# Will this change to a Trainium2 kernel pass its check?

The kernel runs 4 model parts in a row (eva02, gmlpl, whispd, pythia410) on the 8 cores of one Trainium2 chip. It is written with Tile and Bass and kept as a source tree under src/, which a build step joins into one file. The check builds it, runs it in the instruction-level simulator with the race detector on, and compares the outputs with a reference. The source before the change passes.

## The change

~~~diff
--- a/src/common/consts.py
+++ b/src/common/consts.py
@@ -12,6 +12,7 @@
         Buf("c.turn48", (96, 96), BF16, first, last),
         Buf("junk", (P, 1024), BF16, first, "e.qkv"),
         Buf("c.wide", (P, 512), BF16, first, last),
+        Buf("half", (64, 512), FP32, first, last),
         Buf("c.half", (P, 8), FP32, first, last),
     ]
 class Consts:
--- a/src/common/tokens.py
+++ b/src/common/tokens.py
@@ -9,12 +9,11 @@
         return nc.tensor.matmul(ps[base : base + own, at], lhsT, rhs[:, at], start=first, stop=last, tile_position=(0, base), skip_group_check=True)
     order = [(i, at) for at in cols for i in range(len(terms))] if halves_last else [(i, at) for i in range(len(terms)) for at in cols]
     return [one(i, at) for i, at in order][0]
-def added(kit, out, x, ps, own, tmp, cols):
-    for at in cols:
-        kit.nc.vector.tensor_tensor(out=tmp[:own, at], in0=x[:, at], in1=ps[:own, at], op=ALU.add)
-        kit.nc.vector.tensor_tensor(out=out[:, at], in0=tmp[:own, at], in1=ps[LOW : LOW + own, at], op=ALU.add)
-def scaled(kit, out, x, scale, ps, own, tmp, cols):
-    for at in cols:
-        kit.nc.vector.scalar_tensor_tensor(out=tmp[:own, at], in0=ps[:own, at], scalar=scale, in1=x[:, at], op0=ALU.mult, op1=ALU.add)
-        kit.nc.vector.scalar_tensor_tensor(out=out[:, at], in0=ps[LOW : LOW + own, at], scalar=scale, in1=tmp[:own, at], op0=ALU.mult, op1=ALU.add)
+def joined(kit, out, ps, own):
+    tmp = kit.arena.fresh("half")
+    kit.nc.scalar.copy(tmp[:own], ps[LOW : LOW + own])
+    kit.nc.vector.tensor_tensor(out=out, in0=ps[:own], in1=tmp[:own], op=ALU.add)
+def scaled(kit, out, x, scale, ps, own):
+    for half, to in ((ps[:own], x), (ps[LOW : LOW + own], out)):
+        kit.nc.vector.scalar_tensor_tensor(out=to, in0=half, scalar=scale, in1=x, op0=ALU.mult, op1=ALU.add)
 
--- a/src/common/vectors.py
+++ b/src/common/vectors.py
@@ -24,7 +24,7 @@
             kit.nc.gpsimd.tensor_copy(wide[:rows, at : at + n], raw[:rows, at : at + n])
             kit.vecs[f"{self.layer}.{name}"] = wide[:rows, at : at + n]
 class Rows:
-    WIDTH = 2816
+    WIDTH = 3200
     def __init__(self, layer, quarter, entries, start=0):
         self.layer, self.row, self.entries, self.at = layer, 32 * quarter, entries, {}
         width = start
--- a/src/common/warm.py
+++ b/src/common/warm.py
@@ -1,9 +1,9 @@
 from src.common.dims import FP32
-EACH = 0.4
-def idle(kit, us):
+EACH = 0.27
+def idle(kit, us, bank=7):
     n = int(us / EACH)
     if n > 0:
-        ps = kit.arena.bank(7, [128, 512], FP32, "warm")
+        ps = kit.arena.bank(bank, [128, 512], FP32, "warm")
         for i in range(n):
             kit.nc.tensor.matmul(ps[:], kit.consts.ones[:], kit.consts.wide[:], start=i == 0, stop=i == n - 1)
 
--- a/src/eva02/attend.py
+++ b/src/eva02/attend.py
@@ -9,12 +9,12 @@
     rings = {n: Ring(kit.arena, f"eva02.{n}.{x}", 3) for n in ("p", "pT")}
     units = [(t0, rows, h) for t0, rows in part.tiles for h in range(2)]
     ps, mx, soft, raw, flat, out = ({} for _ in range(6))
-    last = len(units) - 1
-    for u in range(-2, last + 3):
-        if u + 2 <= last:
-            ps[u + 2] = score(kit, scores, *units[u + 2])
-        if 0 <= u + 1 <= last:
-            mx[u + 1] = maximum(kit, ps[u + 1], units[u + 1][1])
+    last, ahead = len(units) - 1, part.banks[0][1] - 1
+    for u in range(-2, last + 4):
+        if 0 <= u + 2 * ahead <= last:
+            ps[u + 2 * ahead] = score(kit, scores, *units[u + 2 * ahead])
+        if 0 <= u + ahead <= last:
+            mx[u + ahead] = maximum(kit, ps[u + ahead], units[u + ahead][1])
         if 0 <= u <= last:
             soft[u] = weights(kit, rings["p"], ps.pop(u), mx.pop(u), units[u][1])
             raw[u] = turn(kit, turned, soft.pop(u), units[u][1])
@@ -25,6 +25,8 @@
             t0, rows, h = units[u - 2]
             out[t0] = out.get(t0) or outs.take([128, rows], FP32, "mix")
             weighted(kit, out[t0], flat.pop(u - 2), rows, h)
+        if 0 <= u - 3 <= last:
+            t0, rows, h = units[u - 3]
             if h == 1:
                 at = part.place(t0)
                 copy_out(kit, "act", kit.buf(f"eva02.mixT.{x}")[:, at : at + rows], out.pop(t0)[:])
--- a/src/eva02/boot.py
+++ b/src/eva02/boot.py
@@ -16,19 +16,15 @@
         for a, b in ((0, 512), (512, 128 * KT)):
             nc.tensor.matmul(ps[:, a:b], kit.consts.widen[:, i, :], flat[:, a:b], start=True, stop=True)
         nc.scalar.copy(kit.buf("eva02." + name)[:], ps[:, : 128 * KT])
-def fold(kit, names):
-    nc, wf = kit.nc, kit.buf("eva02.wf")
-    g, b = kit.vecs["eva02.first.g_a.16"], kit.vecs["eva02.first.b_a.16"]
-    ps = kit.arena.bank(6, [1, 3 * 128], FP32, "bias")
-    for name in names:
-        i, w = "qkv".index(name), kit.buf("eva02.w" + name)
-        for c in range(CH):
+def fold(kit, name, engine):
+    nc, wf, w, i = kit.nc, kit.buf("eva02.wf"), kit.buf("eva02.w" + name), "qkv".index(name)
+    g, b = kit.vecs["eva02.first.g_a" + (".16" if engine == "dve" else "")], kit.vecs["eva02.first.b_a.16"]
+    for c in range(CH):
+        if engine == "dve":
             nc.vector.tensor_scalar(out=wf[:, c, i, :], in0=w[:, c, :], scalar1=g[:, c : c + 1], scalar2=None, op0=ALU.mult)
-        here = slice(128 * i, 128 * i + 128)
-        chain(kit, ps[:, here], ((b[:, c : c + 1], w[:, c, :]) for c in range(CH)))
-        nc.vector.tensor_tensor(out=kit.buf("eva02.biases")[:, i, :], in0=ps[:, here], in1=kit.buf("eva02.bqkv")[:, i, :], op=ALU.add)
-def residuals(kit):
-    for part in PARTS:
-        xo, xb = (kit.buf(f"eva02.{n}.{part.name}") for n in ("xo", "xb"))
-        kit.nc.vector.tensor_tensor(out=xb[:], in0=xo[:], in1=kit.buf("eva02.bo")[: part.own, :], op=ALU.add)
+        else:
+            nc.scalar.mul(wf[:, c, i, :], w[:, c, :], g[:, c : c + 1])
+    ps = kit.arena.bank(6, [1, 128], FP32, "bias")
+    chain(kit, ps[:], ((b[:, c : c + 1], w[:, c, :]) for c in range(CH)))
+    nc.vector.tensor_tensor(out=kit.buf("eva02.biases")[:, i, :], in0=ps[:], in1=kit.buf("eva02.bqkv")[:, i, :], op=ALU.add)
 
--- a/src/eva02/down.py
+++ b/src/eva02/down.py
@@ -6,10 +6,10 @@
 def run(kit, part, bank, gram_bank, wait):
     nc, x, own = kit.nc, part.name, part.own
     w = [kit.buf(f"eva02.wdown#{i}") for i in range(6)]
-    x1, y = kit.buf(f"eva02.xb.{x}"), kit.buf(f"eva02.y.{x}")
+    x1, y = kit.buf(f"eva02.x1.{x}"), kit.buf(f"eva02.y.{x}")
     gains = kit.vecs["eva02.g_hid.16"].rearrange("p (r t) -> p r t", t=HT)
     yield Wait(wait)
-    ps, gram = kit.arena.bank(bank, [128, D], FP32, "down"), kit.arena.bank(gram_bank, [own, own + 1], FP32, "gram")
+    ps, gram = [kit.arena.bank(bank + i, [128, 512], FP32, "down") for i in range(2)], kit.arena.bank(gram_bank, [own, own + 1], FP32, "gram")
     for t in range(HT):
         raw, hg = kit.buf(f"eva02.hidall.{x}#{t}"), kit.buf(f"eva02.hg.{x}#{t}")
         nc.vector.tensor_tensor(out=hg[:], in0=raw[:, :, :own], in1=gains[:, :, t].unsqueeze(2).to_broadcast([HP, CORES, own]), op=ALU.mult)
@@ -21,15 +21,12 @@
             mv = statistics(kit, gram, own)
             pre(kit, x1, mv, own)
         terms = [(hg[:, r, :], w[2 * t + r // 4][:, r % 4, :], t == 0 and r < 2, t == HT - 1 and r >= CORES - 2) for r in range(CORES)]
-        for r in range(0, CORES, 4):
-            if t < HT - 1:
-                tokens.products(kit, ps, own, HALVES, terms[r : r + 4])
-                yield Work(1.1)
-        if t == HT - 1:
-            for half in HALVES:
-                tokens.products(kit, ps, own, (half,), terms)
-                yield Work(1.1)
-    tokens.scaled(kit, y[:], x1[:], mv[:, 1:2], ps, own, x1, HALVES)
+        order = [(r, i) for r in range(0, CORES, 4) for i in range(2)] if t < HT - 1 else [(r, i) for i in range(2) for r in range(0, CORES, 4)]
+        for r, i in order:
+            tokens.products(kit, ps[i], own, (slice(0, 512),), [(a, w[:, HALVES[i]], f, l) for a, w, f, l in terms[r : r + 4]])
+            yield Work(0.55)
+    for i, at in enumerate(HALVES):
+        tokens.scaled(kit, y[:, at], x1[:, at], mv[:, 1:2], ps[i], own)
 def statistics(kit, gram, own):
     nc = kit.nc
     mv, junk = kit.small.tile([own, 4], FP32, name="hid_mv"), kit.small.tile([own, own], FP32, name="hid_junk")
--- a/src/eva02/load.py
+++ b/src/eva02/load.py
@@ -18,7 +18,6 @@
     for part in PARTS:
         xo = kit.buf(f"eva02.xo.{part.name}")
         load(sp, [f"eva02.xo.{part.name}"], [(xo[row : row + n, :], ins["eva02_x"][bass.ds(kit.pid * n + t0, n), :]) for t0, n, row in part.pieces])
-    load(sp, ["eva02.bo"], [(kit.buf("eva02.bo")[:], ins["eva02_b_o"].rearrange("(o n) -> o n", o=1).to_broadcast([64, D]))])
     load(sp, ["eva02.cols"], COLS.moves(kit))
 def stream(kit):
     def whole(name, src):
@@ -27,6 +26,8 @@
     whole("eva02.wo", ins["eva02_w_o"].rearrange("(k p) n -> p k n", p=128))
     for key in ("gate", "up"):
         whole("eva02.w" + key, ins[f"eva02_w_{key}"].rearrange("(p c) n -> p c n", c=CH))
+    src = ins["eva02_w_down"].rearrange("(k p) n -> p k n", p=HP)
+    whole("eva02.wslice", src[:, :, bass.ds(kit.pid * 128, 128)])
     src = ins["eva02_w_down"].rearrange("(r t p) n -> p t r n", t=HT, p=HP)
     for k in range(2 * HT):
         whole(f"eva02.wdown#{k}", src[:, k // 2, 4 * (k % 2) : 4 * (k % 2) + 4, :])
--- a/src/eva02/mix.py
+++ b/src/eva02/mix.py
@@ -3,19 +3,28 @@
 from src.common.dims import CORES, FP32
 from src.common.interleave import Wait, Work
 from src.eva02.config import CH, D, EPS
+from src.eva02.plan import ROWS
 HALVES = (slice(0, 512), slice(512, D))
 def run(kit, part, bank, turn_bank, turns):
     x, own = part.name, part.own
-    mixall, wo, x1, n2, h2T = kit.buf(f"eva02.mixall.{x}"), kit.buf("eva02.wo"), *(kit.buf(f"eva02.{n}.{x}") for n in ("xb", "n2", "h2T"))
-    yield Wait(3.0)
-    ps = kit.arena.bank(bank, [128, D], FP32, "wo")
-    first = tokens.products(kit, ps, own, HALVES, ((mixall[:, r, :], wo[:, r, :], r < 2, r >= CORES - 2) for r in range(CORES)), halves_last=True)
-    kit.gate(f"e.mix.{x}", first)
-    yield Work(2.2)
-    tokens.added(kit, x1[:], x1[:], ps, own, x1, HALVES)
-    mv = norm.row_stats(kit, x1[:], own, D, EPS)
+    mixall, wo, x1, n2, h2T = kit.buf(f"eva02.mixall.{x}"), kit.buf("eva02.wo"), *(kit.buf(f"eva02.{n}.{x}") for n in ("x1", "n2", "h2T"))
+    ps = [kit.arena.bank(bank + i, [128, 512], FP32, "wo") for i in range(2)]
+    for i, at in enumerate(HALVES):
+        kit.nc.tensor.matmul(ps[i][:own], kit.consts.ident[:own, :own], kit.buf(f"eva02.xo.{x}")[:, at], start=True, stop=False, skip_group_check=True)
+        kit.nc.tensor.matmul(ps[i][:own], ROWS.ones(kit, own), kit.vecs["eva02.b_o"][:, at], start=False, stop=False, skip_group_check=True)
+    yield Work(1.1) if own < 64 else Wait(2.0)
+    for i, at in enumerate(HALVES):
+        terms = [(mixall[:, r, :], wo[:, r, at], r == 1, r >= CORES - 2) for r in range(CORES)]
+        first = tokens.products(kit, ps[i], own, (slice(0, 512),), terms)
+        kit.gate(f"e.mix.{x}", first)
+        yield Work(1.1)
+    stats = kit.small.tile([128, 2, 6], FP32, name="ln_stats")
+    for i, at in enumerate(HALVES):
+        tokens.joined(kit, x1[:, at], ps[i], own)
+        kit.nc.vector.bn_stats(out=stats[:own, i, :], in_=x1[:, at])
+    mv = norm.finish_stats(kit, stats[:own], own, EPS)
     norm.apply(kit, n2[:], x1[:], mv, own)
-    yield Wait(3.0)
+    yield Wait(2.5)
     norm.feature_major(kit, Banks(kit.arena, turn_bank, turns), n2[:], own, CH, lambda c: h2T[:, c, :], kit.vecs["eva02.g_m"], kit.vecs["eva02.b_m"])
     for i in range(2):
         kit.wires.gather(kit.buf(f"eva02.h2all{i}.{x}")[:], h2T[:, 4 * i : 4 * i + 4, :], "R p c j -> S p R c j")
--- a/src/eva02/plan.py
+++ b/src/eva02/plan.py
@@ -5,7 +5,7 @@
 LAST = {"b": "g.in", "r": "w.self"}
 FIRST = Columns("eva02.first", [(n, f"eva02_{n}", 128, CH, by_partition(CH)) for n in ("g_a", "b_a")], "boot", "e.qkv")
 COLS = Columns("eva02", [(n, f"eva02_{n}", 128, CH, by_partition(CH)) for n in ("g_m", "b_m")], "boot", "g.out")
-ROWS = Rows("eva02", 0, [("b_down", "eva02_b_down", D, as_row)])
+ROWS = Rows("eva02", 0, [(n, "eva02_" + n, D, as_row) for n in ("b_down", "b_o")])
 BLOCKS = [(f"eva02.{n}", f"eva02_{n}", HT, HP, plain) for n in ("b_gate", "b_up")] + [(f"eva02.{n}", f"eva02_{n}", HCH, HP, plain) for n in ("g_hid", "b_hid")]
 def bufs():
     one = [
@@ -22,9 +22,9 @@
         ("kT", (P, N), BF16, "e.qkv", "e.down"),
         ("v", (P, KT, P), BF16, "e.qkv", "e.down"),
         ("wo", (P, CORES, D), BF16, "e.attend", "g.in"),
-        ("bo", (64, D), BF16, "boot", "e.qkv"),
         *((f"w{n}", (P, CH, HT * HP), BF16, "e.attend", "g.gate") for n in ("gate", "up")),
         *((f"wdown#{k}", (HP, 4, D), BF16, "e.attend", "g.out") for k in range(2 * HT)),
+        ("wslice", (HP, HCH, P), BF16, "e.attend", "e.mlp"),
         ("own12", (2, P), FP32, "e.mix", "e.mlp"),
         ("two12", (2, 2, P), BF16, "e.mix", "e.mlp"),
         ("s1", (64, D), FP32, "e.mix", "g.out"),
@@ -38,8 +38,8 @@
         x, own, n, last = part.name, part.own, part.n, LAST[part.name]
         attend = ("e.attend", "e.attend" if x == "b" else "e.down")
         mine = [
-            ("xo", (own, D), BF16, "boot", "e.qkv"),
-            ("xb", (own, D), FP32, "boot", last),
+            ("xo", (own, D), BF16, "boot", "g.in"),
+            ("x1", (own, D), FP32, "e.mix", last),
             ("mixT", (P, n), BF16, "e.attend", "e.mix" if x == "b" else "g.in"),
             ("n2", (own, D), BF16, "e.mix", last),
             ("h2T", (P, CH, own), BF16, "e.mix", last),
--- a/src/eva02/qkv.py
+++ b/src/eva02/qkv.py
@@ -1,9 +1,11 @@
+from src.common import warm
 from src.common.arena import Banks, Ring
 from src.common.dims import ALU, FP32
 from src.common.interleave import Work
 from src.common.matmul import chain, copy_out
 from src.eva02 import boot, norm
 from src.eva02.config import CH, KT
+from src.eva02.plan import FIRST
 def run(kit):
     ns, banks, vbank = Ring(kit.arena, "eva02.n", 2), Banks(kit.arena, 0, 2), Banks(kit.arena, 6, 2)
     mv, ps = {}, {}
@@ -13,13 +15,18 @@
     def turn(i):
         ps[i] = norm.turn(kit, i, mv[i], ns, banks)
     stats(0, 1)
+    FIRST.widen(kit)
     stats(2)
     turn(0)
     stats(3, 4)
     turn(1)
     norm.leave(kit, 0, ps[0], "dve")
     boot.angles(kit)
-    boot.fold(kit, "kv")
+    warm.idle(kit, 1.2, 5)
+    boot.fold(kit, "v", "dve")
+    warm.idle(kit, 1.2, 5)
+    boot.fold(kit, "k", "dve")
+    warm.idle(kit, 0.6, 5)
     turn(2)
     norm.leave(kit, 1, ps[1], "dve")
     values(kit, vbank, 0)
@@ -30,7 +37,7 @@
     norm.leave(kit, 3, ps[3], "dve")
     rotate(kit, "k", 0, 256, k, 5)
     turn(4)
-    boot.fold(kit, "q")
+    boot.fold(kit, "q", "act")
     values(kit, vbank, 2)
     q = product(kit, "q", 128, 256, 2)
     norm.leave(kit, 4, ps[4], "act")
--- a/src/eva02/terms.py
+++ b/src/eva02/terms.py
@@ -1,20 +1,18 @@
-from concourse import bass
 from src.common.dims import ALU, FP32, P
 from src.common.interleave import Wait, Work
-from src.eva02.config import D, HCH, HT
+from src.eva02.config import D, HCH
 from src.vectors import BLOCKS
 HALVES = (slice(0, 512), slice(512, D))
 ROWS = 64
 def run(kit, bank, spread_bank):
     nc = kit.nc
-    w = [kit.buf(f"eva02.wdown#{i}") for i in range(6)]
+    w = kit.buf("eva02.wslice")
     own, two, every = (kit.buf("eva02." + n) for n in ("own12", "two12", "all12"))
     at = BLOCKS.at["eva02.g_hid"][0]
     gb = kit.buf("vec.cols16")[:112, at : at + 2 * HCH]
     ps = kit.arena.bank(bank, [2, P], FP32, "s12")
     for k in range(HCH):
-        r, t = k // HT, k % HT
-        nc.tensor.matmul(ps[:], gb[:, k::HCH], w[2 * t + r // 4][:, r % 4, bass.ds(kit.pid * P, P)], start=k == 0, stop=k == HCH - 1)
+        nc.tensor.matmul(ps[:], gb[:, k::HCH], w[:, k, :], start=k == 0, stop=k == HCH - 1)
     nc.vector.tensor_copy(two[:, 0, :], ps[:])
     nc.vector.tensor_tensor(out=own[:], in0=ps[:], in1=two[:, 0, :], op=ALU.subtract)
     nc.vector.tensor_copy(two[:, 1, :], own[:])
--- a/src/schedule.py
+++ b/src/schedule.py
@@ -2,7 +2,7 @@
 from src.common import arena, consts, exchange, results, warm
 from src.common.arena import Banks, Ring
 from src.common.dims import BF16, CORES
-from src.common.interleave import Fillers, marked
+from src.common.interleave import Filler, Fillers, marked
 from src.common.kit import Kit
 from src.common.stream import Stream
 from src.common.vectors import Rows
@@ -62,7 +62,7 @@
 def begin(kit):
     kit.consts = consts.Consts(kit)
     kit.consts.warm(kit)
-    warm.idle(kit, 5.0)
+    warm.idle(kit, 4.5)
     e_load.first(kit)
     w_load.memory(kit)
     kit.nc.gpsimd.memset(kit.buf("vec.rows")[:], 0.0)
@@ -85,7 +85,6 @@
     fill.chain(e_qkv.run(kit))
     e_boot.blanks(kit)
     e_plan.COLS.widen(kit)
-    e_boot.residuals(kit)
     fill.add("q", e_qkv.rest_of_q(kit))
     fill.add("turn", w_prep.turn_memory(kit, 6))
     fill.finish("q", "turn")
@@ -98,12 +97,11 @@
     fill.add("rest", *(marked(*item) for item in rest.items()))
     fill.chain(e_attend.run(kit, pb))
     enter(kit, "e.mix")
-    fill.chain(e_mix.run(kit, pb, 0, 2, 2))
-    kit.stream.pump("eva02.wdown#1", kit.gates["e.mix.b"])
+    fill.chain(e_mix.run(kit, pb, 0, 2, 2), lambda: kit.stream.pump("eva02.wdown#1", kit.gates["e.mix.b"]))
+    fill.queue[:0] = [Filler("terms", e_terms.run(kit, 6, 7))]
     enter(kit, "e.mlp")
-    fill.chain(e_mlp.run(kit, pb, Banks(kit.arena, 0, 4), 4.0), lambda: kit.stream.pump("gmlpl.wpos", kit.gates["e.mlp.b"]))
+    fill.chain(e_mlp.run(kit, pb, Banks(kit.arena, 0, 4), 4.5), lambda: kit.stream.pump("gmlpl.wpos", kit.gates["e.mlp.b"]))
     g_prep.lower(kit)
-    fill.add("terms", e_terms.run(kit, 6, 7))
     fill.add("spatial", g_prep.turn(kit, Banks(kit.arena, 6, 2)), g_prep.terms(kit, Banks(kit.arena, 6, 2)))
     fill.finish("terms")
     enter(kit, "e.down")
--- a/src/whispd/plan.py
+++ b/src/whispd/plan.py
@@ -10,7 +10,7 @@
     "w.mlp",
 )
 BLOCKS = [("whispd.b_up", "whispd_b_up", HT, 128, plain)]
-HEAD_ROWS = Rows("whispd", 0, [(n, "whispd_" + n, TRIO, as_row) for n in HEADS_OF], start=1152)
+HEAD_ROWS = Rows("whispd", 0, [(n, "whispd_" + n, TRIO, as_row) for n in HEADS_OF], start=2048)
 ROWS = Rows(
     "whispd",
     2,
~~~

## Review

The diff raises Rows.WIDTH from 2816 to 3200, adds b_o to the eva02 rows and moves the whispd HEAD_ROWS start from 1152 to 2048. This look, from the vectors.py hunk, asks how Rows assigns columns, which rows each instance occupies, and what ROWS.ones(kit, own) returns.

~~~text
$ cat -n src/common/vectors.py | sed -n '1,70p'
1	from src.common.arena import Buf
2	from src.common.dims import BF16, FP32
3	class Columns:
4	    def __init__(self, layer, entries, first, last):
5	        self.layer, self.entries, self.width, self.at = layer, entries, 0, {}
6	        for name, _, rows, n, _ in entries:
7	            self.at[name] = (rows, self.width, n)
8	            self.width += n
9	        self.first, self.last = first, last
10	    def plan(self):
11	        return [
12	            Buf(f"{self.layer}.cols", (128, self.width), BF16, self.first, self.last),
13	            Buf(f"{self.layer}.wide", (128, self.width), FP32, self.first, self.last),
14	        ]
15	    def moves(self, kit):
16	        tile = kit.buf(f"{self.layer}.cols")
17	        for name, key, _, _, how in self.entries:
18	            rows, at, n = self.at[name]
19	            kit.vecs[f"{self.layer}.{name}.16"] = tile[:rows, at : at + n]
20	            yield tile[:rows, at : at + n], how(kit, kit.ins[key])
21	    def widen(self, kit):
22	        raw, wide = kit.buf(f"{self.layer}.cols"), kit.buf(f"{self.layer}.wide")
23	        for name, (rows, at, n) in self.at.items():
24	            kit.nc.gpsimd.tensor_copy(wide[:rows, at : at + n], raw[:rows, at : at + n])
25	            kit.vecs[f"{self.layer}.{name}"] = wide[:rows, at : at + n]
26	class Rows:
27	    WIDTH = 2816
28	    def __init__(self, layer, quarter, entries, start=0):
29	        self.layer, self.row, self.entries, self.at = layer, 32 * quarter, entries, {}
30	        width = start
31	        for name, _, n, _ in entries:
32	            self.at[name] = (width, n)
33	            width += n
34	        assert width <= self.WIDTH
35	    @classmethod
36	    def plan(cls):
37	        return [Buf("rows", (97, cls.WIDTH), BF16, "boot", "p.out")]
38	    def moves(self, kit):
39	        tile = kit.buf("rows")
40	        for name, key, n, how in self.entries:
41	            at, _ = self.at[name]
42	            kit.vecs[f"{self.layer}.{name}"] = tile[self.row : self.row + 1, at : at + n]
43	            yield tile[self.row : self.row + 1, at : at + n], how(kit, kit.ins[key])
44	    def ones(self, kit, n):
45	        return kit.consts.ones[self.row : self.row + 1, :n]
46	class Blocks:
47	    def __init__(self, entries):
48	        self.entries, self.at, self.n = entries, {}, 0
49	        for name, _, blocks, rows, _ in entries:
50	            self.at[name] = (self.n, blocks, rows)
51	            self.n += blocks
52	        assert self.n <= 128
53	    def plan(self):
54	        return [
55	            Buf("vec.rows", (self.n, 128), BF16, "boot", "e.attend"),
56	            Buf("vec.cols16", (128, self.n), BF16, "e.attend", "g.out"),
57	            Buf("vec.cols", (128, self.n), FP32, "e.attend", "p.out"),
58	        ]
59	    def moves(self, kit):
60	        tile = kit.buf("vec.rows")
61	        for name, key, blocks, rows, how in self.entries:
62	            at, _, _ = self.at[name]
63	            yield tile[at : at + blocks, :rows], how(kit, kit.ins[key]).rearrange("(k p) -> k p", p=rows)
64	    def turn(self, kit, bank):
65	        ps = kit.arena.bank(bank, [128, self.n], BF16, "vec")
66	        narrow, wide = kit.buf("vec.cols16"), kit.buf("vec.cols")
67	        kit.nc.tensor.transpose(ps[:], kit.buf("vec.rows")[:], kit.consts.ident[: self.n, : self.n])
68	        kit.nc.vector.tensor_copy(wide[:], ps[:])
69	        kit.nc.vector.tensor_copy(narrow[:], ps[:])
70	        for name, (at, blocks, rows) in self.at.items():
~~~

Rows packs names consecutively from start in one shared tile, row 32 times quarter; both eva02 and whispd HEAD_ROWS use quarter 0, so eva02 b_o must end before column 2048. This look, from D, CH, PARTS and HCH in the diff, asks what sizes they have and what part.banks and pieces hold in src/eva02/config.py.

~~~text
$ cat -n src/eva02/config.py | sed -n '1,60p'
1	from dataclasses import dataclass
2	N, D, HEADS, HD = 640, 1024, 16, 64
3	HID = 2688
4	EPS = 1e-6
5	CH = 8
6	HT, HP = 3, 112
7	HCH = HID // HP
8	KT = N // 128
9	OWNER_ROWS = 64
10	@dataclass(frozen=True)
11	class Part:
12	    name: str
13	    own: int
14	    pieces: tuple
15	    tiles: tuple
16	    shared: bool
17	    banks: tuple
18	    @property
19	    def n(self):
20	        return 8 * self.own
21	    def place(self, token):
22	        at = 0
23	        for t0, n, _ in self.pieces:
24	            if t0 <= token < t0 + 8 * n:
25	                return at + token - t0
26	            at += 8 * n
27	        raise ValueError(token)
28	PART_B = Part(
29	    "b",
30	    64,
31	    ((128, 24, 0), (320, 40, 24)),
32	    ((128, 128), (256, 128), (384, 128), (512, 128)),
33	    True,
34	    ((0, 2, 2), (4, 2, 1), (6, 2, 1)),
35	)
36	PART_R = Part("r", 16, ((0, 16, 0),), ((0, 128),), False, ((4, 1, 2), (6, 1, 1), (7, 1, 1)))
37	PARTS = (PART_B, PART_R)
~~~

Sizes shown: D is 1024, so eva02 b_down spans 0 to 1024 and b_o 1024 to 2048; part b has own 64 and score banks (0,2,2), giving ahead 1, part r has (4,1,2), giving ahead 0. This look, from the plan.py hunks, asks the lifetimes of all12, two12, h2all, hidall and neighbours, and which buffers peers write.

~~~text
$ cat -n src/eva02/plan.py | sed -n '1,68p'
1	from src.common.arena import Buf, ring_bufs
2	from src.common.dims import BF16, CORES, FP32, P
3	from src.common.vectors import Columns, Rows, as_row, by_partition, plain
4	from src.eva02.config import CH, D, HCH, HP, HT, KT, N, PARTS
5	LAST = {"b": "g.in", "r": "w.self"}
6	FIRST = Columns("eva02.first", [(n, f"eva02_{n}", 128, CH, by_partition(CH)) for n in ("g_a", "b_a")], "boot", "e.qkv")
7	COLS = Columns("eva02", [(n, f"eva02_{n}", 128, CH, by_partition(CH)) for n in ("g_m", "b_m")], "boot", "g.out")
8	ROWS = Rows("eva02", 0, [("b_down", "eva02_b_down", D, as_row)])
9	BLOCKS = [(f"eva02.{n}", f"eva02_{n}", HT, HP, plain) for n in ("b_gate", "b_up")] + [(f"eva02.{n}", f"eva02_{n}", HCH, HP, plain) for n in ("g_hid", "b_hid")]
10	def bufs():
11	    one = [
12	        ("cs", (P, KT, 64), BF16, "boot", "e.qkv"),
13	        ("csT", (64, N), BF16, "boot", "e.qkv"),
14	        *((f"w{n}", (P, CH, P), BF16, "boot", "e.qkv") for n in "qkv"),
15	        ("wf", (P, CH, 3, P), BF16, "boot", "e.qkv"),
16	        ("hT", (P, CH, N), BF16, "e.qkv", "e.qkv"),
17	        ("cosT", (P, N), BF16, "boot", "e.qkv"),
18	        ("sinT", (P, N), BF16, "boot", "e.qkv"),
19	        ("bqkv", (1, 3, P), BF16, "boot", "e.qkv"),
20	        ("biases", (1, 3, P), BF16, "boot", "e.qkv"),
21	        ("qT", (P, N), BF16, "e.qkv", "e.down"),
22	        ("kT", (P, N), BF16, "e.qkv", "e.down"),
23	        ("v", (P, KT, P), BF16, "e.qkv", "e.down"),
24	        ("wo", (P, CORES, D), BF16, "e.attend", "g.in"),
25	        ("bo", (64, D), BF16, "boot", "e.qkv"),
26	        *((f"w{n}", (P, CH, HT * HP), BF16, "e.attend", "g.gate") for n in ("gate", "up")),
27	        *((f"wdown#{k}", (HP, 4, D), BF16, "e.attend", "g.out") for k in range(2 * HT)),
28	        ("own12", (2, P), FP32, "e.mix", "e.mlp"),
29	        ("two12", (2, 2, P), BF16, "e.mix", "e.mlp"),
30	        ("s1", (64, D), FP32, "e.mix", "g.out"),
31	        ("s2", (64, D), FP32, "e.mix", "g.out"),
32	    ]
33	    out = [Buf("eva02." + n, *rest) for n, *rest in one]
34	    out += [Buf(f"eva02.x#{i}", (P, D), BF16, "boot", "e.qkv") for i in range(KT)]
35	    out += ring_bufs("eva02.n", 2, (P, D), BF16, "e.qkv", "e.qkv")
36	    out += ring_bufs("eva02.rope", 4, (P, 320), BF16, "e.qkv", "e.qkv")
37	    for part in PARTS:
38	        x, own, n, last = part.name, part.own, part.n, LAST[part.name]
39	        attend = ("e.attend", "e.attend" if x == "b" else "e.down")
40	        mine = [
41	            ("xo", (own, D), BF16, "boot", "e.qkv"),
42	            ("xb", (own, D), FP32, "boot", last),
43	            ("mixT", (P, n), BF16, "e.attend", "e.mix" if x == "b" else "g.in"),
44	            ("n2", (own, D), BF16, "e.mix", last),
45	            ("h2T", (P, CH, own), BF16, "e.mix", last),
46	            ("y", (own, D), BF16, "e.down", "w.mlp"),
47	        ]
48	        out += [Buf(f"eva02.{a}.{x}", *rest) for a, *rest in mine]
49	        out += ring_bufs(f"eva02.p.{x}", 3, (P, N), BF16, *attend)
50	        out += ring_bufs(f"eva02.pT.{x}", 3, (P, KT, P), BF16, *attend)
51	        out += ring_bufs(f"eva02.sg.{x}", 2, (HP, n), BF16, "e.mlp", last)
52	        out += ring_bufs(f"eva02.hid.{x}", HT, (HP, n), BF16, "e.mlp", last)
53	        out += ring_bufs(f"eva02.hg.{x}", HT, (HP, CORES, own), BF16, "e.down", last)
54	    return out + FIRST.plan() + COLS.plan()
55	def landing():
56	    out = [Buf("eva02.all12", (2, 2, CORES, P), BF16, "boot", "e.down")]
57	    for part in PARTS:
58	        x, own, last = part.name, part.own, LAST[part.name]
59	        out += [Buf(f"eva02.mixall.{x}", (P, CORES, own), BF16, "boot", "e.mix" if x == "b" else "g.in")]
60	        out += [Buf(f"eva02.h2all{i}.{x}", (P, CORES, CH // 2, own), BF16, "boot", last) for i in range(2)]
61	        out += [Buf(f"eva02.hidall.{x}#{t}", (HP, CORES, own + 1), BF16, "boot", last) for t in range(HT)]
62	    return out
~~~

This look, from the schedule.py hunks that queue the terms filler ahead of e.mlp and add a gate callback to e.mix, asks which fillers, banks and phases stand around e.mix, and where both part b and part r run e_mix.

~~~text
$ cat -n src/schedule.py | sed -n '22,101p'
22	from src.gmlpl import load as g_load
23	from src.gmlpl import out as g_out
24	from src.gmlpl import plan as g_plan
25	from src.gmlpl import prep as g_prep
26	from src.pythia410 import attend as p_attend
27	from src.pythia410 import load as p_load
28	from src.pythia410 import out as p_out
29	from src.pythia410 import plan as p_plan
30	from src.pythia410 import prep as p_prep
31	from src.pythia410 import qkv as p_qkv
32	from src.vectors import BLOCKS
33	from src.whispd import cross_attn as w_cross
34	from src.whispd import load as w_load
35	from src.whispd import mlp as w_mlp
36	from src.whispd import plan as w_plan
37	from src.whispd import prep as w_prep
38	from src.whispd import self_attn as w_self
39	STAGES = (
40	    "boot", "e.qkv", "e.attend", "e.mix", "e.mlp", "e.down", "g.in", "g.gate", "g.out",
41	    "w.self", "w.cross", "w.mlp", "p.attend", "p.out", "end",
42	)
43	def run(tc, ins, outs):
44	    landing = e_plan.landing() + g_plan.landing() + w_plan.landing() + p_plan.landing()
45	    bufs = consts.plan("boot", "end") + Rows.plan() + BLOCKS.plan() + landing + e_plan.bufs() + g_plan.bufs() + w_plan.bufs() + p_plan.bufs()
46	    with ExitStack() as stack:
47	        plan = stack.enter_context(arena.opened(tc, bufs, STAGES))
48	        small = stack.enter_context(tc.tile_pool(name="small", bufs=6))
49	        kit = Kit(tc, ins, outs, plan, small, pid=tc.nc.partition_id(), fill=Fillers())
50	        kit.stream = Stream(kit)
51	        kit.fill.idle = lambda us: warm.idle(kit, us)
52	        y0 = tc.nc.dram_tensor("y0_all", [CORES, 80, e_config.D], BF16)
53	        y1 = tc.nc.dram_tensor("y1_all", [416, CORES, g_config.SLICE], BF16)
54	        kit.mem = tc.nc.dram_tensor("mem_all", [CORES, 128, 6, 192], BF16)
55	        dsts = [kit.buf(b.name)[:] for b in landing] + [y0[:, :, :], y1[:, :, :], kit.mem[:, :, :, :]]
56	        kit.wires = stack.enter_context(exchange.opened(tc, dsts, 48))
57	        stack.enter_context(tc.manual_schedule())
58	        begin(kit)
59	        layers(kit, y0, y1)
60	def enter(kit, stage):
61	    kit.arena.now = stage
62	def begin(kit):
63	    kit.consts = consts.Consts(kit)
64	    kit.consts.warm(kit)
65	    warm.idle(kit, 5.0)
66	    e_load.first(kit)
67	    w_load.memory(kit)
68	    kit.nc.gpsimd.memset(kit.buf("vec.rows")[:], 0.0)
69	    kit.stream.now(kit.nc.sync, ["vec.rows"], BLOCKS.moves(kit))
70	    e_load.owned(kit)
71	    for load in (e_load.stream, g_load.stream, w_load.stream, p_load.stream):
72	        load(kit)
73	def vectors(kit):
74	    sp, load = kit.nc.sync, kit.stream.now
75	    load(sp, ["rows"], [*e_plan.ROWS.moves(kit), *g_plan.ROWS.moves(kit), *w_plan.HEAD_ROWS.moves(kit), *w_plan.ROWS.moves(kit), *p_plan.ROWS.moves(kit)])
76	    load(sp, ["gmlpl.cols"], g_plan.COLS.moves(kit))
77	    load(sp, ["whispd.cols"], w_plan.COLS.moves(kit))
78	    load(sp, ["pythia410.cols"], p_plan.COLS.moves(kit))
79	    load(sp, ["pythia410.angle"], p_load.angles(kit))
80	def layers(kit, y0, y1):
81	    fill, pb, pr = kit.fill, e_config.PART_B, e_config.PART_R
82	    gb, gc = g_config.PART_B, g_config.PART_C
83	    kit.ropes = Ring(kit.arena, "eva02.rope", 4)
84	    enter(kit, "e.qkv")
85	    fill.chain(e_qkv.run(kit))
86	    e_boot.blanks(kit)
87	    e_plan.COLS.widen(kit)
88	    e_boot.residuals(kit)
89	    fill.add("q", e_qkv.rest_of_q(kit))
90	    fill.add("turn", w_prep.turn_memory(kit, 6))
91	    fill.finish("q", "turn")
92	    enter(kit, "e.attend")
93	    kit.stream.pump("eva02.wup")
94	    vectors(kit)
95	    BLOCKS.turn(kit, 7)
96	    rest = {"r.attend": e_attend.run(kit, pr), "r.mix": e_mix.run(kit, pr, 4, 6, 2)}
97	    rest |= {"r.mlp": e_mlp.run(kit, pr, Banks(kit.arena, 4, 4), 6.0), "r.down": e_down.run(kit, pr, 4, 6, 4.0)}
98	    fill.add("rest", *(marked(*item) for item in rest.items()))
99	    fill.chain(e_attend.run(kit, pb))
100	    enter(kit, "e.mix")
101	    fill.chain(e_mix.run(kit, pb, 0, 2, 2))
~~~

The plan and schedule lines gave: all12 is a landing buffer living boot to e.down, rows load in vectors() after e.qkv, and part r fillers use banks 4 to 7 while terms now takes 6 and 7 ahead of them. This look, from arena.fresh and arena.bank in the diff, asks how src/common/arena.py places buffers, checks stages and orders bank reuse.

~~~text
$ cat -n src/common/arena.py | sed -n '1,80p'
1	from contextlib import contextmanager
2	from dataclasses import dataclass
3	from concourse import bass
4	from src.common.dims import BANK, bytes_of
5	@dataclass(frozen=True)
6	class Buf:
7	    name: str
8	    shape: tuple
9	    dtype: object
10	    first: str
11	    last: str
12	def place(bufs, stages, limit):
13	    at = {s: i for i, s in enumerate(stages)}
14	    items = []
15	    for b in bufs:
16	        lo, hi = at[b.first], at[b.last]
17	        assert lo <= hi, b
18	        items.append((b.name, bytes_of(b.shape, b.dtype), lo, hi))
19	    assert len({n for n, *_ in items}) == len(items), "two buffers of one name"
20	    keys = (
21	        lambda i: (-i[1] * (1 + i[3] - i[2]), i[0]),
22	        lambda i: (-i[1], i[2], i[0]),
23	        lambda i: (i[2], -i[3], -i[1], i[0]),
24	        lambda i: (-(i[3] - i[2]), -i[1], i[0]),
25	    )
26	    worst = []
27	    for key in keys:
28	        order = sorted(items, key=key)
29	        for _ in range(40):
30	            out, top, late = lowest(order)
31	            if top <= limit:
32	                return out
33	            worst.append((top, late))
34	            order.remove(late)
35	            order.insert(0, late)
36	    raise AssertionError(f"SBUF plan: {min(worst)} for {limit}")
37	def lowest(order):
38	    put, out, top, late = [], {}, 0, None
39	    for item in order:
40	        name, size, lo, hi = item
41	        here = 0
42	        for o, e in sorted((o, o + s) for o, s, l, h in put if l <= hi and lo <= h):
43	            if here + size <= o:
44	                break
45	            here = max(here, e)
46	        put.append((here, size, lo, hi))
47	        out[name] = here
48	        if here + size > top:
49	            top, late = here + size, item
50	    return out, top, late
51	class Arena:
52	    def __init__(self, sbuf, psum, bufs, stages, limit):
53	        self.sbuf, self.psum = sbuf, psum
54	        self.bufs = {b.name: b for b in bufs}
55	        self.offsets = place(bufs, stages, limit)
56	        self.tiles = {}
57	        self.count = 0
58	        self.at = {s: i for i, s in enumerate(stages)}
59	        self.now = stages[0]
60	    def get(self, name):
61	        if name not in self.tiles:
62	            self.tiles[name] = self.fresh(name)
63	        self.check(name)
64	        return self.tiles[name]
65	    def check(self, name):
66	        b = self.bufs[name]
67	        assert self.at[b.first] <= self.at[self.now] <= self.at[b.last], f"{name} lives from {b.first} to {b.last}, not in {self.now}"
68	    def fresh(self, name):
69	        b = self.bufs[name]
70	        self.check(name)
71	        self.count += 1
72	        return self.sbuf.tile(list(b.shape), b.dtype, name=f"{name.replace('.', '_')}_{self.count}", offset=self.offsets[name])
73	    def bank(self, bank, shape, dtype, name):
74	        self.count += 1
75	        return self.psum.tile(list(shape), dtype, name=f"ps_{name}_{self.count}", offset=bank * BANK)
76	class Banks:
77	    def __init__(self, arena, first, turns, width=1):
78	        self.arena, self.first, self.turns, self.width, self.n = arena, first, turns, width, 0
79	    def take(self, shape, dtype, name):
80	        b = self.first + (self.n % self.turns) * self.width
~~~

The arena places buffers by stage lifetimes, asserts each fetch lies within its stages, and gives banks fixed offsets as new tiles. This look, continuing from the schedule.py hunk, asks what runs between e.mix and the end: filler order, banks 6 and 7 owners, and whether terms ends before e.down.

~~~text
$ cat -n src/schedule.py | sed -n '96,155p'
96	    rest = {"r.attend": e_attend.run(kit, pr), "r.mix": e_mix.run(kit, pr, 4, 6, 2)}
97	    rest |= {"r.mlp": e_mlp.run(kit, pr, Banks(kit.arena, 4, 4), 6.0), "r.down": e_down.run(kit, pr, 4, 6, 4.0)}
98	    fill.add("rest", *(marked(*item) for item in rest.items()))
99	    fill.chain(e_attend.run(kit, pb))
100	    enter(kit, "e.mix")
101	    fill.chain(e_mix.run(kit, pb, 0, 2, 2))
102	    kit.stream.pump("eva02.wdown#1", kit.gates["e.mix.b"])
103	    enter(kit, "e.mlp")
104	    fill.chain(e_mlp.run(kit, pb, Banks(kit.arena, 0, 4), 4.0), lambda: kit.stream.pump("gmlpl.wpos", kit.gates["e.mlp.b"]))
105	    g_prep.lower(kit)
106	    fill.add("terms", e_terms.run(kit, 6, 7))
107	    fill.add("spatial", g_prep.turn(kit, Banks(kit.arena, 6, 2)), g_prep.terms(kit, Banks(kit.arena, 6, 2)))
108	    fill.finish("terms")
109	    enter(kit, "e.down")
110	    fill.chain(e_down.run(kit, pb, 0, 2, 1.0))
111	    w_prep.send_memory(kit)
112	    kit.wires.gather(y0[:, 0:64, :], kit.buf("eva02.y.b")[:], "R p f -> S R p f")
113	    fill.add("mask", w_prep.causal(kit, 6))
114	    fill.finish("spatial")
115	    fill.reach("r.attend")
116	    enter(kit, "g.in")
117	    g_plan.COLS.widen(kit)
118	    kit.stream.pump("gmlpl.wu", kit.gates["e.down.b"])
119	    fill.chain(g_inproj.gather(kit, Banks(kit.arena, 2, 2)))
120	    fill.chain(g_inproj.side_half(kit, gb, Banks(kit.arena, 0, 2), g_config.SOURCES[:2]))
121	    fill.chain(g_inproj.gate_half(kit, gb, Banks(kit.arena, 2, 2)))
122	    fill.reach("r.mix")
123	    enter(kit, "g.gate")
124	    kit.stream.pump("whispd.wcv", kit.gates["g.in.b"])
125	    fill.chain(g_gate.run(kit, gb, 0, 0.5, True))
126	    fill.reach("r.mlp")
127	    enter(kit, "g.out")
128	    g_prep.picks(kit)
129	    w_plan.COLS.widen(kit)
130	    kit.stream.pump("whispd.wcq", kit.gates["g.gate.b"])
131	    fill.chain(g_out.run(kit, g_config.ODD, 0, 3.5))
132	    kit.wires.gather(kit.buf("whispd.x")[:].rearrange("p (r f) -> p r f", f=g_config.SLICE), kit.buf("gmlpl.sum.odd")[:], "R p f -> S p R f")
133	    fill.finish("rest")
134	    enter(kit, "w.self")
135	    w_prep.compact(kit)
136	    fill.add("source", w_prep.source(kit, 6))
137	    kit.stream.pump("whispd.wo2", kit.gates["g.out.odd"])
138	    kit.consts.turned_rows(kit)
139	    fill.finish("mask")
140	    kit.wires.gather(y0[:, 64:80, :], kit.buf("eva02.y.r")[:], "R p f -> S R p f")
141	    fill.chain(w_self.run(kit))
142	    fill.finish("source")
143	    kit.stream.pump("whispd.wdown", kit.gates["w.heads.q"])
144	    fill.add("gmlp", g_inproj.side_half(kit, gc, Banks(kit.arena, 6, 2), g_config.SOURCES[2:]), g_inproj.gate_half(kit, gc, Banks(kit.arena, 6, 2)), g_gate.run(kit, gc, 6, 3.0, False), *(g_out.run(kit, o, 6, 4.0) for o in g_config.OTHERS))
145	    results.split_rows(kit, kit.outs[0], y0, [(row, 0, 8, j0, n) for part, base in ((pb, 0), (pr, 64)) for row, n, j in part.pieces for j0 in [base + j]])
146	    enter(kit, "w.cross")
147	    fill.chain(w_cross.run(kit))
148	    enter(kit, "w.mlp")
149	    fill.chain(w_mlp.run(kit))
150	    fill.finish("gmlp")
151	    at = 0
152	    for o in g_config.OTHERS:
153	        kit.wires.gather(y1[at : at + o.rows], kit.buf(f"gmlpl.sum.{o.name}")[:], "R p f -> S p R f")
154	        row, step = o.part.t0 + o.first, o.step
155	        dst = kit.outs[1][row : row + step * (o.rows - 1) + 1 : step, :]
~~~

Old code appended terms behind rest and finished it before e.down; the change puts it first in the queue while r.attend, which uses banks 4 to 7, need only be reached before g.in. This look, from Filler and Fillers in the diff, asks how src/common/interleave.py advances the queue and when callbacks run.

~~~text
$ cat -n src/common/interleave.py | sed -n '1,80p'
1	from dataclasses import dataclass, field
2	class Work(float):
3	    pass
4	class Wait(float):
5	    pass
6	class Mark(str):
7	    pass
8	def marked(name, steps):
9	    yield from steps
10	    yield Mark(name)
11	@dataclass
12	class Filler:
13	    name: str
14	    steps: object
15	    ready: float = 0.0
16	@dataclass
17	class Fillers:
18	    now: float = 0.0
19	    queue: list = field(default_factory=list)
20	    open: object = None
21	    marks: set = field(default_factory=set)
22	    idle: object = None
23	    def add(self, name, *stages):
24	        self.queue.append(Filler(name, (what for steps in stages for what in steps), self.now))
25	    def step(self):
26	        f = self.open
27	        try:
28	            what = next(f.steps)
29	        except StopIteration:
30	            self.queue.remove(f)
31	            self.open = None
32	            return
33	        if isinstance(what, Mark):
34	            self.marks.add(what)
35	        elif isinstance(what, Wait):
36	            f.ready, self.open = self.now + what, None
37	        else:
38	            self.now += what
39	    def reach(self, mark):
40	        while mark not in self.marks:
41	            if self.open is None:
42	                self.open = next((f for f in self.queue if f.ready <= self.now), None)
43	            if self.open is None:
44	                self.now = min(f.ready for f in self.queue)
45	                continue
46	            self.step()
47	    def spend(self, us):
48	        end = self.now + us
49	        while self.now < end:
50	            if self.open is None:
51	                self.open = next((f for f in self.queue if f.ready <= self.now), None)
52	            if self.open is None:
53	                until = min([end, *(f.ready for f in self.queue)])
54	                self.idle(until - self.now)
55	                self.now = until
56	                continue
57	            self.step()
58	    def finish(self, *names):
59	        while left := [f for f in self.queue if f.name in names]:
60	            if self.open is None:
61	                self.open = left[0]
62	            self.step()
63	    def chain(self, steps, then=None):
64	        for what in steps:
65	            if isinstance(what, Wait):
66	                self.spend(what)
67	                continue
68	            self.now += what
69	            if then:
70	                then()
71	                then = None
~~~

Fillers switch at a Wait; the open one keeps running across Work, so a bank held across a Wait can meet another filler that uses the same bank. Hazards named: score slots in attend, banks held over e.mix's new Wait, terms against rest on banks 6 and 7, gate set twice, row columns, SBUF growth. This look, from the attend.py hunk, asks how many score tiles are live.

~~~text
$ cat -n src/eva02/attend.py | sed -n '1,75p'
1	from src.common.arena import Banks, Ring
2	from src.common.dims import ACT, ALU, AX, BF16, FP32
3	from src.common.interleave import Work
4	from src.common.matmul import copy_out
5	from src.eva02.config import HD, KT, N
6	def run(kit, part):
7	    x = part.name
8	    scores, turned, outs = (Banks(kit.arena, *b) for b in part.banks)
9	    rings = {n: Ring(kit.arena, f"eva02.{n}.{x}", 3) for n in ("p", "pT")}
10	    units = [(t0, rows, h) for t0, rows in part.tiles for h in range(2)]
11	    ps, mx, soft, raw, flat, out = ({} for _ in range(6))
12	    last = len(units) - 1
13	    for u in range(-2, last + 3):
14	        if u + 2 <= last:
15	            ps[u + 2] = score(kit, scores, *units[u + 2])
16	        if 0 <= u + 1 <= last:
17	            mx[u + 1] = maximum(kit, ps[u + 1], units[u + 1][1])
18	        if 0 <= u <= last:
19	            soft[u] = weights(kit, rings["p"], ps.pop(u), mx.pop(u), units[u][1])
20	            raw[u] = turn(kit, turned, soft.pop(u), units[u][1])
21	        if 0 <= u - 1 <= last:
22	            flat[u - 1] = rings["pT"].take()
23	            copy_out(kit, "act" if part.shared and u % 2 else "dve", flat[u - 1][:, :, : units[u - 1][1]], raw.pop(u - 1)[:])
24	        if 0 <= u - 2 <= last:
25	            t0, rows, h = units[u - 2]
26	            out[t0] = out.get(t0) or outs.take([128, rows], FP32, "mix")
27	            weighted(kit, out[t0], flat.pop(u - 2), rows, h)
28	            if h == 1:
29	                at = part.place(t0)
30	                copy_out(kit, "act", kit.buf(f"eva02.mixT.{x}")[:, at : at + rows], out.pop(t0)[:])
31	        yield Work(1.6)
32	    at = 0
33	    for _, own, row in part.pieces:
34	        mixT = kit.buf(f"eva02.mixT.{x}")[:, at : at + 8 * own]
35	        kit.wires.scatter(kit.buf(f"eva02.mixall.{x}")[:, :, row : row + own], mixT, "R p (S j) -> S p R j", j=own)
36	        at += 8 * own
37	def score(kit, banks, t0, rows, h):
38	    head, kT = slice(HD * h, HD * h + HD), kit.buf("eva02.kT")
39	    ps = banks.take([rows, 1024], FP32, "score")
40	    for a, b in ((0, 512), (512, N)):
41	        kit.nc.tensor.matmul(ps[:, a:b], kit.buf("eva02.qT")[head, t0 : t0 + rows], kT[head, a:b], start=True, stop=True)
42	    return ps
43	def maximum(kit, ps, rows):
44	    mx = kit.small.tile([128, 1], FP32, name="row_max")
45	    kit.nc.vector.tensor_reduce(out=mx[:rows], in_=ps[:, :N], axis=AX.X, op=ALU.max, negate=True)
46	    return mx
47	def weights(kit, ring, ps, mx, rows):
48	    nc, p, sums = kit.nc, ring.take(), kit.small.tile([128, 2], FP32, name="row_sum")
49	    nc.scalar.activation(p[:rows], ps[:, :N], ACT.Exp, bias=mx[:rows], accum_out=sums[:rows, 0:1])
50	    nc.vector.reciprocal(sums[:rows, 1:2], sums[:rows, 0:1])
51	    nc.vector.tensor_scalar(out=p[:rows], in0=p[:rows], scalar1=sums[:rows, 1:2], scalar2=None, op0=ALU.mult)
52	    return p
53	def turn(kit, banks, p, rows):
54	    ps = banks.take([128, KT, rows], BF16, "pT")
55	    for kt in range(KT):
56	        kit.nc.tensor.transpose(ps[:, kt, :], p[:rows, 128 * kt : 128 * kt + 128], kit.consts.ident[:rows, :rows])
57	    return ps
58	def weighted(kit, out, pT, rows, h):
59	    at, v = slice(HD * h, HD * h + HD), kit.buf("eva02.v")
60	    for kt in range(KT):
61	        kit.nc.tensor.matmul(out[at, :], v[:, kt, at], pT[:, kt, :rows], start=kt == 0, stop=kt == KT - 1)
~~~

Part r takes one score slot and with ahead 0 scores each unit after the previous one's weights; copy-out one step later fits outs' slots. This look, from ROWS, gate, tokens.scaled and finish_stats in the diff, asks which other Rows share quarter 0, who else calls the changed helpers, and how gate stores a second call.

~~~text
$ grep -rnE 'Rows\(|as_row|TRIO.*= |HEADS_OF =|finish_stats|def gate|self\.gates|FIRST\.|tokens\.(added|scaled|joined)|eva02\.(xb|bo|b_o)\b|LOW =|terms\.run|boot\.(fold|residuals)|opened\(' src
src/gmlpl/inproj.py:31:def gate_half(kit, part, banks):
src/gmlpl/gate.py:31:    def gate(m):
src/gmlpl/plan.py:4:from src.common.vectors import Columns, Rows, as_row, by_partition, plain
src/gmlpl/plan.py:16:ROWS = Rows(
src/gmlpl/plan.py:19:    [("b_v", "gmlpl_b_in0", CHANNELS, lambda kit, ap: as_row(kit, mine(HID)(kit, ap))), ("b_s", "gmlpl_b_s0", CHANNELS, as_row)]
src/gmlpl/plan.py:20:    + [("b_out", "gmlpl_b_out0", SLICE, as_row)]
src/schedule.py:47:        plan = stack.enter_context(arena.opened(tc, bufs, STAGES))
src/schedule.py:56:        kit.wires = stack.enter_context(exchange.opened(tc, dsts, 48))
src/schedule.py:88:    e_boot.residuals(kit)
src/schedule.py:106:    fill.add("terms", e_terms.run(kit, 6, 7))
src/common/tokens.py:2:LOW = 64
src/common/norm.py:9:    return finish_stats(kit, stats[:rows], rows, eps)
src/common/norm.py:10:def finish_stats(kit, stats, rows, eps):
src/common/kit.py:21:    def gate(self, stage, ins):
src/common/kit.py:22:        self.gates.setdefault(stage, ins)
src/common/arena.py:93:def opened(tc, bufs, stages):
src/common/vectors.py:77:def as_row(kit, ap):
src/common/exchange.py:15:def opened(tc, dsts, sends):
src/whispd/config.py:7:TRIO = 3 * HD
src/whispd/plan.py:3:from src.common.vectors import Columns, Rows, as_row, by_partition, plain
src/whispd/plan.py:5:HEADS_OF = ("b_q", "b_k", "b_v", "b_cq", "b_ck", "b_cv")
src/whispd/plan.py:13:HEAD_ROWS = Rows("whispd", 0, [(n, "whispd_" + n, TRIO, as_row) for n in HEADS_OF], start=1152)
src/whispd/plan.py:14:ROWS = Rows(
src/whispd/plan.py:17:    [("b_down", "whispd_b_down", SLICE, as_row)]
src/whispd/plan.py:18:    + [(n, "whispd_" + n, D, as_row) for n in ("b_o", "b_co")],
src/pythia410/plan.py:3:from src.common.vectors import Columns, Rows, as_row, by_partition, plain
src/pythia410/plan.py:12:ROWS = Rows(
src/pythia410/plan.py:15:    [(n, "pythia410_" + n, 128, as_row) for n in ("b_q", "b_k", "b_v")] + [(n, "pythia410_" + n, SLICE, as_row) for n in ("b_o", "b_down")],
src/eva02/boot.py:33:        kit.nc.vector.tensor_tensor(out=xb[:], in0=xo[:], in1=kit.buf("eva02.bo")[: part.own, :], op=ALU.add)
src/eva02/down.py:9:    x1, y = kit.buf(f"eva02.xb.{x}"), kit.buf(f"eva02.y.{x}")
src/eva02/down.py:32:    tokens.scaled(kit, y[:], x1[:], mv[:, 1:2], ps, own, x1, HALVES)
src/eva02/mix.py:15:    tokens.added(kit, x1[:], x1[:], ps, own, x1, HALVES)
src/eva02/plan.py:3:from src.common.vectors import Columns, Rows, as_row, by_partition, plain
src/eva02/plan.py:8:ROWS = Rows("eva02", 0, [("b_down", "eva02_b_down", D, as_row)])
src/eva02/plan.py:54:    return out + FIRST.plan() + COLS.plan()
src/eva02/load.py:13:    load(sp, ["eva02.first.cols"], FIRST.moves(kit))
src/eva02/load.py:21:    load(sp, ["eva02.bo"], [(kit.buf("eva02.bo")[:], ins["eva02_b_o"].rearrange("(o n) -> o n", o=1).to_broadcast([64, D]))])
src/eva02/qkv.py:22:    boot.fold(kit, "kv")
src/eva02/qkv.py:33:    boot.fold(kit, "q")
~~~

The grep shows gate keeps the first instruction through setdefault, tokens.added and tokens.scaled are called from mix.py and down.py alone, six TRIO names fill HEAD_ROWS, and quarters of gmlpl and pythia410 remain unprinted. This look, from exchange.opened and the gather in terms, asks whether moving the all12 gather earlier lets one send's semaphore count meet another's wait.

~~~text
$ cat -n src/common/exchange.py | sed -n '1,80p'
1	from contextlib import contextmanager
2	from src.common.dims import GROUP
3	class Wires:
4	    def __init__(self, cc):
5	        self.cc, self.left = cc, list(cc.sems)
6	    def _send(self, dst, src, **how):
7	        sem = self.left.pop(0)
8	        inc = self.cc.remote_dma_broadcast_einops(dst, src, remote_sem=sem, **how)
9	        self.cc.wait_inc(sem, inc, acquire=[dst])
10	    def gather(self, dst, src, pattern):
11	        self._send(dst, src, repeat=pattern)
12	    def scatter(self, dst, src, pattern, **sizes):
13	        self._send(dst, src, rearrange=pattern, sizes=sizes or None)
14	@contextmanager
15	def opened(tc, dsts, sends):
16	    with tc.collective(replica_groups=GROUP, shared_outs=dsts, sems=sends) as cc:
17	        yield Wires(cc)
~~~

Each send takes its own semaphore from the list and names it, with its destination under acquire=, in one wait_inc call, so reordering gathers mixes no counts as far as these lines show. This look, from the terms.py hunk that drops the bass and HT imports and from its place ahead of rest, asks whether other lines use those names and which banks stay held across its Wait.

~~~text
$ cat -n src/eva02/terms.py | sed -n '1,60p'
1	from concourse import bass
2	from src.common.dims import ALU, FP32, P
3	from src.common.interleave import Wait, Work
4	from src.eva02.config import D, HCH, HT
5	from src.vectors import BLOCKS
6	HALVES = (slice(0, 512), slice(512, D))
7	ROWS = 64
8	def run(kit, bank, spread_bank):
9	    nc = kit.nc
10	    w = [kit.buf(f"eva02.wdown#{i}") for i in range(6)]
11	    own, two, every = (kit.buf("eva02." + n) for n in ("own12", "two12", "all12"))
12	    at = BLOCKS.at["eva02.g_hid"][0]
13	    gb = kit.buf("vec.cols16")[:112, at : at + 2 * HCH]
14	    ps = kit.arena.bank(bank, [2, P], FP32, "s12")
15	    for k in range(HCH):
16	        r, t = k // HT, k % HT
17	        nc.tensor.matmul(ps[:], gb[:, k::HCH], w[2 * t + r // 4][:, r % 4, bass.ds(kit.pid * P, P)], start=k == 0, stop=k == HCH - 1)
18	    nc.vector.tensor_copy(two[:, 0, :], ps[:])
19	    nc.vector.tensor_tensor(out=own[:], in0=ps[:], in1=two[:, 0, :], op=ALU.subtract)
20	    nc.vector.tensor_copy(two[:, 1, :], own[:])
21	    kit.wires.gather(every[:], two[:], "R p i f -> S p i R f")
22	    yield Work(2.0)
23	    yield Wait(4.0)
24	    sums = [every[:, i].rearrange("p r f -> p (r f)") for i in range(2)]
25	    for i, out in enumerate((kit.buf("eva02.s1"), kit.buf("eva02.s2"))):
26	        pick = kit.consts.ident[0:2, i : i + 1].to_broadcast([2, ROWS])
27	        for at in HALVES:
28	            ps = kit.arena.bank(spread_bank, [ROWS, 512], FP32, "spread")
29	            nc.tensor.matmul(ps[:], pick, sums[0][:, at], start=True, stop=False)
30	            nc.tensor.matmul(ps[:], pick, sums[1][:, at], start=False, stop=i == 0)
31	            if i == 1:
32	                nc.tensor.matmul(ps[:], kit.consts.ones[0:1, :ROWS], kit.vecs["eva02.b_down"][0:1, at], start=False, stop=True)
33	            nc.scalar.copy(out[:, at], ps[:])
34	            yield Work(0.7)
~~~

Terms used bass and HT in replaced lines alone, holds no bank across its Wait, and r.mix's new first yield is Work. This look, from Rows quarters and the SBUF plan, asks which quarter gmlpl takes and what limit place() receives.

~~~text
$ grep -rnE '^    [0-3],$|start=[0-9]+\)|limit\)|limit =|Arena\(|LIMIT|def (pump|now|add|opened)|\(t0, own\)|base = |for i, \(lhsT|pump\(.*e\.|self\.(queue|items|left|todo|names)|\bdma_start|yield Wait\(|def whole|Banks\(kit\.arena, [567]' src
src/gmlpl/inproj.py:13:    yield Wait(1.5)
src/gmlpl/inproj.py:22:    yield Wait(4.0)
src/gmlpl/gate.py:10:    yield Wait(wait)
src/gmlpl/gate.py:19:    yield Wait(2.0)
src/gmlpl/gate.py:22:    def add(m, i, s0, rows):
src/gmlpl/plan.py:18:    1,
src/gmlpl/load.py:4:    def whole(name, src):
src/gmlpl/out.py:26:    yield Wait(wait)
src/schedule.py:102:    kit.stream.pump("eva02.wdown#1", kit.gates["e.mix.b"])
src/schedule.py:104:    fill.chain(e_mlp.run(kit, pb, Banks(kit.arena, 0, 4), 4.0), lambda: kit.stream.pump("gmlpl.wpos", kit.gates["e.mlp.b"]))
src/schedule.py:107:    fill.add("spatial", g_prep.turn(kit, Banks(kit.arena, 6, 2)), g_prep.terms(kit, Banks(kit.arena, 6, 2)))
src/schedule.py:118:    kit.stream.pump("gmlpl.wu", kit.gates["e.down.b"])
src/schedule.py:130:    kit.stream.pump("whispd.wcq", kit.gates["g.gate.b"])
src/schedule.py:144:    fill.add("gmlp", g_inproj.side_half(kit, gc, Banks(kit.arena, 6, 2), g_config.SOURCES[2:]), g_inproj.gate_half(kit, gc, Banks(kit.arena, 6, 2)), g_gate.run(kit, gc, 6, 3.0, False), *(g_out.run(kit, o, 6, 4.0) for o in g_config.OTHERS))
src/schedule.py:156:        kit.nc.sync.dma_start(out=dst, in_=y1[at : at + o.rows].rearrange("p r f -> p (r f)"))
src/schedule.py:158:    kit.nc.sync.dma_start(out=kit.outs[1][1:192:2, :], in_=kit.buf("whispd.x")[:])
src/schedule.py:161:        kit.nc.sync.dma_start(out=kit.outs[2][row : row + 48, :], in_=y2[at : at + 48, :768])
src/common/tokens.py:8:        base = LOW * (i % 2)
src/common/tokens.py:12:def added(kit, out, x, ps, own, tmp, cols):
src/common/reduce.py:4:def add_up(kit, ps, every, turn, biases, ones):
src/common/reduce.py:7:    return [nc.tensor.matmul(ps, lhsT, rhs, start=i == 0, stop=i == len(terms) - 1) for i, (lhsT, rhs) in enumerate(terms)][0]
src/common/interleave.py:23:    def add(self, name, *stages):
src/common/interleave.py:24:        self.queue.append(Filler(name, (what for steps in stages for what in steps), self.now))
src/common/interleave.py:30:            self.queue.remove(f)
src/common/interleave.py:42:                self.open = next((f for f in self.queue if f.ready <= self.now), None)
src/common/interleave.py:44:                self.now = min(f.ready for f in self.queue)
src/common/interleave.py:51:                self.open = next((f for f in self.queue if f.ready <= self.now), None)
src/common/interleave.py:53:                until = min([end, *(f.ready for f in self.queue)])
src/common/interleave.py:59:        while left := [f for f in self.queue if f.name in names]:
src/common/arena.py:12:def place(bufs, stages, limit):
src/common/arena.py:52:    def __init__(self, sbuf, psum, bufs, stages, limit):
src/common/arena.py:55:        self.offsets = place(bufs, stages, limit)
src/common/arena.py:93:def opened(tc, bufs, stages):
src/common/arena.py:94:    limit = 204 * 1024
src/common/arena.py:96:        yield Arena(sbuf, psum, bufs, stages, limit)
src/common/stream.py:7:    def now(self, engine, names, moves):
src/common/stream.py:14:                    engine.dma_start(out=dst, in_=src).then_inc(sem, 16)
src/common/stream.py:15:    def add(self, name, moves):
src/common/stream.py:17:    def pump(self, last, gate=None):
src/common/results.py:7:        kit.nc.sync.dma_start(out=out[r : r + n, :], in_=z[:n, :cols])
(71 lines in all)
~~~

The last grep showed gmlpl in quarter 1, base = LOW * (i % 2) in products, and a 204 * 1024 limit; pythia410's quarter and the body of pump were not shown. The SBUF total and the stream's semaphores stay open.

## Verdict

1. The change seeds e.mix with xo and b_o on PE, splits banks, moves terms ahead of rest, adds wslice and half, and moves whispd's rows.
2. Rows: eva02 fills columns 0 to 2048; HEAD_ROWS starts at 2048. vectors.py:34 asserts the end against 3200. gmlpl is in quarter 1; pythia410's quarter was not shown.
3. Banks: interleave.py:35-38 switches fillers at Wait, not at Work. terms.py:14-23 finishes its bank 6 reads before its Wait; r.mix now yields Work after seeding, so banks 4 and 5 stay with the open filler. Part b holds banks 0 and 1 over Wait(2.0), while rest uses 4 to 7.
4. PSUM starts: tokens.py:8 alternates base by i, so r == 1 starts the LOW half and the seed starts the other.
5. Attend: part r issues weights for unit 0 before scoring unit 1 into its single slot; part b keeps its order of scores, maxima and weights.
6. Stages: wslice, own12 and two12 end at e.mlp, and finish("terms") precedes e.down; xo lives to g.in, and reach("r.mix") comes in g.in.
7. Semaphores: exchange.py:7 takes one per send, so moving the all12 gather mixes no counts; kit.py:22 keeps the first gate.
8. Open and weighing most: SBUF growth under the limit at arena.py:94, and the body of pump. Placement tries many orders, so it likely fits.

Forecast: passes.

## The check

~~~text
tile_stack_eva02_gmlpl_whispd_pythia410.py: 51 modules, 1972 lines
Relative error of output 0 in the simulator: 4.868e-03
Relative error of output 1 in the simulator: 6.220e-03
Relative error of output 2 in the simulator: 7.743e-03
Relative error of output 3 in the simulator: 8.309e-03
1 passed
~~~

## What the pass rests on

The changed kernel passed, with the largest relative error at 8.309e-03, which does not show why. The body of pump and of now were left open. From stream.py:7-17 in the last grep, this look asks whether the loads that fill rows are ordered among themselves, should whispd's columns again start at 1152 under b_o.

~~~text
$ cat -n src/common/stream.py | sed -n '1,45p'
1	from concourse import mybir
2	TURNS = 20
3	class Stream:
4	    def __init__(self, kit):
5	        self.kit, self.loads, self.count = kit, [], 0
6	        self.sems = [kit.tc.alloc_semaphore(f"load{i}") for i in range(TURNS)]
7	    def now(self, engine, names, moves):
8	        kit, sem = self.kit, self.sems[self.count % TURNS]
9	        self.count += 1
10	        tiles, moves = [kit.buf(n) for n in names], list(moves)
11	        with kit.tc.tile_critical(name=f"load_{self.count}", done={(sem, 16 * len(moves)): tiles}):
12	            with kit.nc.allow_non_contiguous_dma(reason="a few values a partition"):
13	                for dst, src in moves:
14	                    engine.dma_start(out=dst, in_=src).then_inc(sem, 16)
15	    def add(self, name, moves):
16	        self.loads.append((name, moves))
17	    def pump(self, last, gate=None):
18	        assert any(name == last for name, _ in self.loads), last
19	        if gate is not None:
20	            nop, dep = self.kit.nc.sync.nop(), mybir.DependencyInfo(mybir.DependencyClass.Sync, mybir.DependencyReason.DATA)
21	            self.kit.tc.add_manual_dep(nop.ins, gate.ins.name, dep, reason="weights beside compute")
22	        while self.loads:
23	            name, moves = self.loads.pop(0)
24	            self.now(self.kit.nc.sync, [name], moves())
25	            if name == last:
26	                return
~~~

Loads of one tile go out in a row on one engine with a shared semaphore and no wait between them; pump, if given a gate, first issues a sync nop that depends on it, then issues the queued loads on sync through the one named last. Overlapped columns could thus end as a race or as wrong values. The start flag in mix.py is the sharper guard: what does the check report when the r = 0 product starts its half afresh?

The kernel now puts xo and b_o into PSUM rows 0 to own by two seed matmuls before the mixall products. In tokens.products, base = LOW * (i % 2) sends r = 0 to those same rows and r = 1 to the LOW rows, so only r == 1 may carry start. With r < 2, as in the old kernel, the r = 0 product should overwrite the seeds; x1 then loses residual and bias, and the outputs should differ from the reference with no race or deadlock.

~~~diff
--- a/src/eva02/mix.py
+++ b/src/eva02/mix.py
@@ -14,7 +14,7 @@
         kit.nc.tensor.matmul(ps[i][:own], ROWS.ones(kit, own), kit.vecs["eva02.b_o"][:, at], start=False, stop=False, skip_group_check=True)
     yield Work(1.1) if own < 64 else Wait(2.0)
     for i, at in enumerate(HALVES):
-        terms = [(mixall[:, r, :], wo[:, r, at], r == 1, r >= CORES - 2) for r in range(CORES)]
+        terms = [(mixall[:, r, :], wo[:, r, at], r < 2, r >= CORES - 2) for r in range(CORES)]
         first = tokens.products(kit, ps[i], own, (slice(0, 512),), terms)
         kit.gate(f"e.mix.{x}", first)
         yield Work(1.1)
~~~

Wrong values: the build and the run likely complete, and output 0 likely shows a large relative error, because x1 lacks xo and b_o; later outputs are likely off too.

~~~text
tile_stack_eva02_gmlpl_whispd_pythia410.py: 51 modules, 1972 lines
Relative error of output 0 in the simulator: 1.106e+00
Relative error of output 1 in the simulator: 1.132e+00
Relative error of output 2 in the simulator: 1.138e+00
Relative error of output 3 in the simulator: 1.134e+00
E   AssertionError: relative error 1.105587e+00 > 2e-2 in output 0
E   assert 1.1055871430976223 < 0.02
1 failed
~~~

## Why

In src/eva02/mix.py two matmuls now put xo and b_o into rows 0 to own of each "wo" bank, the first with start=True. tokens.products places term i at base = LOW * (i % 2), so r = 0 adds onto the seeded rows and r = 1 opens the LOW rows; hence start is r == 1. With r < 2 as the sole change, the run completed, but output 0 had a relative error of 1.106e+00 against the 2e-2 limit. That run does not separate xo from b_o, nor do the two runs isolate row columns, filler order or SBUF placement. In the versions that passed, the first matmul into each row half of each wo column half carried start and later ones there did not; a later start on the seeded rows gave wrong values.

Read before the verdict: src/common/vectors.py:1-70, src/eva02/config.py:1-60, src/eva02/plan.py:1-68, src/schedule.py:22-101, src/common/arena.py:1-80, src/schedule.py:96-155, src/common/interleave.py:1-80, src/eva02/attend.py:1-75, src/common/exchange.py:1-80, src/eva02/terms.py:1-60.
